# Will this change to a Trainium2 kernel pass its check?

The kernel runs 3 model parts in a row (falcon, hunyuan, whisper) on the 8 cores of one Trainium2 chip. It is written with Tile and Bass and kept as a source tree under src/, which a build step joins into one file. The check builds it, runs it in the instruction-level simulator with the race detector on, and compares the outputs with a reference. The source before the change passes.

## The change

~~~diff
--- a/src/hunyuan/ffn.py
+++ b/src/hunyuan/ffn.py
@@ -96,7 +96,7 @@
             if tt == 0:
                 k.outg[tt].share(k.exchange, o[:], "sent")
             else:
-                k.outg[tt].to_rank0(k.exchange, o[:], own=True, group="down")
+                k.outg[tt].to_rank0(k.exchange, o[:], own=True, group="rows")
     def settle(self):
         self.k.exchange.settle("down")
     def store(self, *tts):
--- a/src/schedule.py
+++ b/src/schedule.py
@@ -23,7 +23,7 @@
     down = Down(h)
     hunyuan.ffn_up(h, down, turn, load_next=lambda: load_whisper(w), load_between=lambda ap: load_k(w, ap))
     tiles = [*hunyuan.down_tiles(h), *whisper.receive_tiles(w)]
-    program.exchange.open(Block(tiles, 11 + 20))
+    program.exchange.open(Block(tiles, 11 + 21))
     whisper.take_rows(w, h.outg[0])
     whisper.start(w)
     whisper.to_x1(w, down)
--- a/src/whisper/loads.py
+++ b/src/whisper/loads.py
@@ -54,11 +54,11 @@
     co += [Load(k.w_coC, [(k.w_coC[64:128], wco[128:192])])]
     return [co, *([load] for load in k.w_cv.loads())]
 def up_weights(k):
+    k.w_up = weight(k, "w_up", UP, 2, frame="up")
+    return [k.w_up.loads()[0:2], k.w_up.loads()[2:3]]
+def last_weights(k):
     landed(k)
-    k.w_up = weight(k, "w_up", UP, 2, frame="up")
-    loads = k.w_up.loads()
-    return [loads[n : n + 2] for n in range(0, len(loads), 2)]
-def down_weights(k):
     k.w_down = weight(k, "w_down", D, 1, NM, frame="down")
-    return [[load] for load in k.w_down.loads()]
+    down = k.w_down.loads()
+    return [k.w_up.loads()[3:], down[0:2], down[2:3], down[3:4], down[4:5]]
 
--- a/src/whisper/plan.py
+++ b/src/whisper/plan.py
@@ -8,7 +8,7 @@
     co_projection, cross_mix, cross_norm, cross_out, cross_q, cross_q_tiles, cross_qc_tile, cross_scores,
     cross_exp, cross_max, cross_spread, cross_transpose, fold_cq, gather_cmix, spread_cq, swap_cq,
 )
-from src.whisper.loads import down_weights, late_weights, load_rest, up_weights
+from src.whisper.loads import last_weights, late_weights, load_rest, up_weights
 from src.whisper.mlp import exchange_partials, final_residual, gather_output, mlp, reduce_columns, up_bias
 from src.whisper.project import o_projection, residual, residual_columns
 from src.whisper.self_attn import (
@@ -94,32 +94,32 @@
     self_mix_transpose(k, (2,))
     self_mix(k, (2,))
     gather_mixC(k)
+    k.bg.loads += up_weights(k)
     k.res1 = residual(k, k.xb, 4, 0, "res1")
-    run("K10 K11 K20 K21")
+    half, total, rows = down.steps(2)
+    run("K10")
+    half()
+    run("K11 K20")
+    total()
+    run("K21")
+    rows()
     run("M0 norms")
     o_projection(k, lambda: run("T30 T31"), lambda: run("T40 K30"), lambda: run("K31"))
 def to_cross_mix(k, down):
     bg, run = k.bg, k.bg.run
+    down.settle()
     down.send(4)
-    bg.loads += up_weights(k)
-    steps = down.steps(2)
+    bg.loads += last_weights(k)
     run("T41")
     fold_cq(k)
     run("M2 K40")
     swap_k(k, 0, 4)
     run("K41")
     spread_cq(k)
-    steps.pop(0)()
-    run("T50 T51")
-    steps.pop(0)()
-    run("v_bias K50 K51")
-    steps.pop(0)()
-    down.deliver(2)
-    run("M4")
+    run("T50 T51 v_bias K50 K51 M4")
     bg.settle()
     swap_k(k, 4, 6)
-    down.settle()
-    bg.loads += down_weights(k)
+    down.deliver(2)
     cross_q(k, lambda: run("V00"))
     run("V01 V10")
     swap_cq(k)
~~~

## Review

Nothing has been printed yet except the change itself, which moves the group of the tile sent by Down, the block count in src/schedule.py, and the weight loads of whisper. In src/whisper/plan.py the settle of Down now precedes send 4. This look asks where tiles 3, 4 and 5 are finished and settled in the rest of that file.

~~~text
$ cat -n src/whisper/plan.py | sed -n '159,230p'
159	    cross_out(k)
160	    gather_cmix(k)
161	def to_output(k, down):
162	    run = k.bg.run
163	    for step in (*down.steps(3), *down.steps(4)):
164	        step()
165	    run("D50 D51")
166	    k.bg.settle()
167	    keep_warm(k, 4, 6)
168	    co_projection(k, lambda: keep_warm(k, 3, 3), lambda: keep_warm(k, 2, 3))
169	    hold(k.nc.sync, k.X2[:])
170	    down.store(0, 1, 2)
171	    final_residual(k)
172	    up_bias(k)
173	    run("D52")
174	    k.bg.settle()
175	    down.send(5)
176	    down.deliver(3)
177	    down.deliver(4)
178	    down.store(3, 4)
179	    keep_warm(k, 5, 6)
180	    mlp(k)
181	    exchange_partials(k)
182	    down.finish(5)
183	    down.store(5)
184	    k.exchange.settle("local")
185	    keep_warm(k, 9, 5)
186	    reduce_columns(k)
187	    gather_output(k)
~~~

Lines 176-183 of src/whisper/plan.py deliver tiles 3, 4 and 5. Open hazard: w_up moved earlier with its landed wait gone. What do landed and weight do?

~~~text
$ cat -n src/whisper/loads.py | sed -n '1,66p'
1	from src.common.base import BF, NC
2	from src.common.ordering import hold
3	from src.common.stream import Load
4	from src.common.vectors import rows_load, side_by_side
5	from src.common.weights import Weight, rows_along
6	from src.whisper.config import CW, D, NF, NK, NM, UP
7	from src.whisper.frames import AHEAD, load_frames
8	def weight(k, name, cols, per=None, n=NK, **how):
9	    return Weight(k, name, rows_along(k.ins[name][:, :], n), n, cols, per, **how)
10	def load_first(k):
11	    ins, early = k.ins, "early"
12	    k.w_qkv = [weight(k, "w_" + n, CW, frame=early) for n in "qkv"]
13	    k.w_ck = weight(k, "w_ck", 320, 5, frame=early)
14	    k.mem = {f: k.ahead(f"mem{f}", [128, D], BF) for f in range(AHEAD, NF)}
15	    k.w_cv = weight(k, "w_cv", 320, 5, frame=early)
16	    k.w_oO = k.ahead("w_oO", [128, NC, CW], BF)
17	    k.w_oC = k.ahead("w_oC", [128, 2, CW], BF)
18	    k.w_cq = weight(k, "w_cq", CW, frame=early)
19	    wo = ins["w_o"][:, :].rearrange("(i r) c -> r i c", r=320)
20	    mid = ins["w_o"][:, :].rearrange("(i r) c -> i r c", r=320)[:, 128:192].rearrange("i (s q) c -> i s (q c)", q=2)
21	    w_o = [Load(k.w_oO, [(k.w_oO[:, 0::2], wo[0:128]), (k.w_oO[:, 1::2], wo[192:320])])]
22	    w_o += [Load(k.w_oC, [(k.w_oC[:].rearrange("p q c -> p (q c)"), mid)])]
23	    w_qkv = [w.load(0) for w in k.w_qkv]
24	    k.rest = [w_o, [*load_frames(k, range(AHEAD, NF)), *k.w_cq.loads()]]
25	    k.first += [load.tile[:] for load in [*w_qkv, *k.w_ck.loads(), *w_o, *k.rest[1], *k.w_cv.loads()]]
26	    k.stream.section("whisper", [vectors(k), w_qkv])
27	def load_k(k, ap):
28	    k.stream.after_arrival("w_ck", k.w_ck.loads(), ap)
29	def load_rest(k):
30	    k.stream.section("whisper_rest", k.rest)
31	def vectors(k):
32	    rows = [
33	        ("rowsA", D, ("g_a", "b_a")), ("rowsB", D, ("g_c", "b_c", "g_m", "b_m")),
34	        ("rowsO", CW, ("b_o", "b_co", "b_down")), ("b_ck", 320, ("b_ck",)), ("b_cv", 320, ("b_cv",)),
35	        ("b_cq", CW, ("b_cq",)), ("b_up", UP, ("b_up",)),
36	    ]
37	    loads = []
38	    for name, width, inputs in rows:
39	        tile = k.ahead(name, [len(inputs), width], BF)
40	        setattr(k, name, tile)
41	        loads.append(rows_load(k, tile, inputs))
42	    k.b_qkv = k.ahead("b_qkv", [1, 3 * CW], BF)
43	    return loads + [side_by_side(k, k.b_qkv, ("b_q", "b_k", "b_v"), CW)]
44	def landed(k):
45	    for ap in k.first:
46	        hold(k.nc.sync, ap)
47	    k.first = []
48	def late_weights(k):
49	    k.w_coO = k.at("w_coO", [128, NC, CW], BF)
50	    k.w_coC = k.at("w_coC", [128, 4, CW], BF)
51	    k.nc.gpsimd.memset(k.w_coC[0:64], 0.0)
52	    wco = k.ins["w_co"][:, :].rearrange("(i r) c -> r i c", r=320)
53	    co = [Load(k.w_coO, [(k.w_coO[:, 0::2], wco[0:128])]), Load(k.w_coO, [(k.w_coO[:, 1::2], wco[192:320])])]
54	    co += [Load(k.w_coC, [(k.w_coC[64:128], wco[128:192])])]
55	    return [co, *([load] for load in k.w_cv.loads())]
56	def up_weights(k):
57	    landed(k)
58	    k.w_up = weight(k, "w_up", UP, 2, frame="up")
59	    loads = k.w_up.loads()
60	    return [loads[n : n + 2] for n in range(0, len(loads), 2)]
61	def down_weights(k):
62	    k.w_down = weight(k, "w_down", D, 1, NM, frame="down")
63	    return [[load] for load in k.w_down.loads()]
~~~

Lines 44-63 show landed holds nc.sync on each tile of k.first, w_up takes frame up and w_down frame down; no offset is printed. This look asks where the frames up and down, the keys part, recv, recv0 and others are placed.

~~~text
$ grep -rnE 'recv0|"part"|"recv|frame|Frame|Ring\(|"up"|kv_late|"t4"|"down"' src
src/hunyuan/plan.py:54:    k.recv = [k.at("recv0", [128, 8, SL], BF)]
src/hunyuan/plan.py:119:    k.recv += [k.at("recv", [128, 8, SL], BF, plus=2816 * i) for i in range(1, NT)]
src/hunyuan/ffn.py:10:    k.t4 = k.ring("t4", [128, 4, SL], F32, 2)
src/hunyuan/ffn.py:35:    ups = [k.bank("up", [128, 8, HALF], F32) for ht in range(HT)]
src/hunyuan/ffn.py:45:    up = k.bank("up", [128, 8, HALF], F32)
src/hunyuan/ffn.py:56:            key, plus = (("part", 0), ("part", 2816), ("part", 5632), ("recv", 0), ("recv0", 0), ("recv0", 0))[tt]
src/hunyuan/ffn.py:57:            self.parts[tt] = k.at(key, [128, D], BF, "part", plus=plus)
src/hunyuan/ffn.py:65:            k.exchange.broadcast(k.recv[tt][:], self.parts[tt][:], "down" if tt else "sent", **how)
src/hunyuan/ffn.py:79:            cell["t4"] = k.t4.next()
src/hunyuan/ffn.py:80:            nc.vector.tensor_tensor(cell["t4"][:], r[:, 0:4, :], r[:, 4:8, :], ALU.add)
src/hunyuan/ffn.py:84:            t4 = cell["t4"]
src/hunyuan/ffn.py:88:            t4, o = cell["t4"], k.o.next()
src/hunyuan/ffn.py:99:                k.outg[tt].to_rank0(k.exchange, o[:], own=True, group="down")
src/hunyuan/ffn.py:101:        self.k.exchange.settle("down")
src/whisper/mlp.py:10:    k.ups = [k.bank("up", [128, 2, T + 2], F32) for m in range(NM)]
src/whisper/mlp.py:88:    k.drain.run("down", [k.hid, k.w_down.chunks[-1][0]], last)
src/whisper/frames.py:8:def load_frames(k, fs):
src/whisper/frames.py:14:    k.stream.section("mem", [load_frames(k, range(AHEAD))])
src/whisper/frames.py:15:def turn_frames(k, f, half, ps):
src/whisper/frames.py:23:        copy(k.nc, ACT, turn_frames(k, f, half, ps), ps[:])
src/whisper/frames.py:24:def alloc_frames(k):
src/whisper/plan.py:128:    k.kv = "kv_late"
src/whisper/loads.py:7:from src.whisper.frames import AHEAD, load_frames
src/whisper/loads.py:12:    k.w_qkv = [weight(k, "w_" + n, CW, frame=early) for n in "qkv"]
src/whisper/loads.py:13:    k.w_ck = weight(k, "w_ck", 320, 5, frame=early)
src/whisper/loads.py:15:    k.w_cv = weight(k, "w_cv", 320, 5, frame=early)
src/whisper/loads.py:18:    k.w_cq = weight(k, "w_cq", CW, frame=early)
src/whisper/loads.py:24:    k.rest = [w_o, [*load_frames(k, range(AHEAD, NF)), *k.w_cq.loads()]]
src/whisper/loads.py:58:    k.w_up = weight(k, "w_up", UP, 2, frame="up")
src/whisper/loads.py:62:    k.w_down = weight(k, "w_down", D, 1, NM, frame="down")
src/whisper/background.py:6:from src.whisper.frames import AHEAD, alloc_frames, turn_frames
src/whisper/background.py:13:    alloc_frames(k)
src/whisper/background.py:21:            dst = turn_frames(k, f, half, pt)
src/whisper/context.py:10:        frames = dict(early=WHISPER_EARLY, up=WHISPER_UP, down=WHISPER_DOWN)
src/whisper/context.py:11:        memory = Memory(program.arena, WHISPER, WHISPER_KEPT, WHISPER_BANKS, **frames)
src/schedule.py:11:from src.whisper.frames import AHEAD, load_ahead, turn_ahead
src/common/arena.py:17:class Frame:
src/common/arena.py:45:    def __init__(self, arena, places, kept, banks, **frames):
src/common/arena.py:47:        self.kept = Frame(arena, kept)
src/common/arena.py:48:        self.frames = {name: Frame(arena, spans) for name, spans in frames.items()}
(67 lines in all)
~~~

Line 56 of src/hunyuan/ffn.py puts parts 4 and 5 at recv0, an open hazard, and src/whisper/context.py lines 10-11 name WHISPER_UP and WHISPER_DOWN as spans. This look asks which file sets those spans.

~~~text
$ grep -rnE 'WHISPER_(EARLY|UP|DOWN|KEPT)\b|^WHISPER|^HUNYUAN|HUNYUAN_KEPT' src
src/hunyuan/context.py:3:from src.common.layout import EARLY, HUNYUAN, HUNYUAN_BANKS, HUNYUAN_KEPT
src/hunyuan/context.py:7:        memory = Memory(program.arena, HUNYUAN, HUNYUAN_KEPT, HUNYUAN_BANKS, early=EARLY)
src/whisper/context.py:4:from src.common.layout import WHISPER, WHISPER_BANKS, WHISPER_DOWN, WHISPER_EARLY, WHISPER_KEPT, WHISPER_UP
src/whisper/context.py:10:        frames = dict(early=WHISPER_EARLY, up=WHISPER_UP, down=WHISPER_DOWN)
src/whisper/context.py:11:        memory = Memory(program.arena, WHISPER, WHISPER_KEPT, WHISPER_BANKS, **frames)
src/common/layout.py:31:HUNYUAN = dict(
src/common/layout.py:43:HUNYUAN_KEPT = [(E3, SHARED[0])]
src/common/layout.py:44:HUNYUAN_BANKS = dict(
src/common/layout.py:53:WHISPER = dict(
src/common/layout.py:58:WHISPER_EARLY = [(E1, R2), (E2, E3), (R4 + 9280, R4 + 17856)]
src/common/layout.py:59:WHISPER_UP = [(E1 + 7680, E1 + 17280), (E2 + 17280, E2 + 19840), (E2 + 3200, E2 + 5760)]
src/common/layout.py:60:WHISPER_DOWN = [(R2, R2 + 7680), (E2 + 5760, E2 + 10880)]
src/common/layout.py:61:WHISPER_BESIDE = [(R3, E2), (R1 + 7680, R1 + 16896), (R5, R5 + 11072), (R4 + 17856, R0), (R0 + 31744, R5),
src/common/layout.py:63:WHISPER_BEHIND = [(R1 + 16896, R1 + 25344)]
src/common/layout.py:64:WHISPER_TAIL = [(R1, R1 + 7680)]
src/common/layout.py:65:WHISPER_KEPT = WHISPER_BESIDE + WHISPER_BEHIND + WHISPER_TAIL
src/common/layout.py:66:WHISPER_BANKS = dict(
src/common/layout.py:82:    for kept in (FALCON_KEPT, HUNYUAN_KEPT + EARLY, WHISPER_KEPT + WHISPER_EARLY, WHISPER_UP + WHISPER_DOWN):
src/common/layout.py:96:    _apart("hunyuan's x beside its first stages", x + norm + first + EARLY + HUNYUAN_KEPT)
src/common/layout.py:99:    _apart("whisper's first weights beside hunyuan's ffn", ffn + HUNYUAN_KEPT + WHISPER_EARLY)
src/common/layout.py:103:    _apart("whisper's first stages beside hunyuan's down projection", down + HUNYUAN_KEPT + WHISPER_EARLY + WHISPER_BESIDE)
src/common/layout.py:104:    late = _of(WHISPER, memT=7680, w_coO=2560, w_coC=1280) + WHISPER_DOWN[:1]
src/common/layout.py:108:    _apart("whisper's x beside its own tiles", late + WHISPER_BESIDE + WHISPER_BEHIND + WHISPER_EARLY)
~~~

The grep points to src/common/layout.py: WHISPER_UP and WHISPER_DOWN are spans within E1, E2 and R2, lines 59-60, and WHISPER_EARLY has spans in E1 and E2 too, line 58. This look asks how the background units issue the loads and which weights K units read.

~~~text
$ cat -n src/whisper/background.py | sed -n '1,80p'
1	from src.common.base import ALU, BF, F32, block
2	from src.common.evacuate import ACT, DVE, copy, shift
3	from src.common.ordering import scoped
4	from src.common.planner import Background
5	from src.whisper.config import HF, NF, NK
6	from src.whisper.frames import AHEAD, alloc_frames, turn_frames
7	from src.whisper.vectors import vector_units
8	def background(k):
9	    clash = lambda pending, name: pending[:1] == "T" and name[0] not in "TD" and pending[1] == name[1]
10	    return Background(k.stream, kv_units(k), clash, lambda: k.last)
11	def kv_units(k):
12	    nc = k.nc
13	    alloc_frames(k)
14	    k.kn = k.keep("kn", [128, 2 * HF], BF)
15	    k.vn = k.keep("vn", [128, NF, 320], BF)
16	    k.b_ckf = k.keep("b_ckf", [128, 3])
17	    k.kv = "kv"
18	    def transpose(f, half):
19	        def unit():
20	            pt = k.bank("memT", [128, 5, 128], BF)
21	            dst = turn_frames(k, f, half, pt)
22	            return lambda: copy(nc, (DVE, ACT)[half], dst, pt[:])
23	        return unit
24	    def k_heads(f, n):
25	        cell = {}
26	        dst, bias = k.kn[:, block(NF * n + f)], k.b_ckf[:, n : n + 1]
27	        cols = slice(192 * n, 192 * n + 128)
28	        def multiply(half):
29	            of_mem = lambda a: k.memT[f][:, a, :]
30	            k.last = k.w_ck.stationary(nc, cell["ps"][:], of_mem, cols, range(5 * half, 5 * half + 5))
31	        def first():
32	            cell["ps"] = k.bank(k.kv, [128, 128], F32)
33	            multiply(0)
34	        def second():
35	            multiply(1)
36	            ps = cell["ps"]
37	            return lambda: shift(nc, (DVE, ACT)[n], dst, ps[:], bias)
38	        def whole():
39	            first()
40	            return second()
41	        return first, second, whole
42	    def k_middle(f):
43	        def unit():
44	            ps = k.bank(k.kv, [128, 128], F32)
45	            for a in range(NK):
46	                for b in range(2):
47	                    nc.tensor.matmul(
48	                        ps[64 * b : 64 * b + 64, :], lhsT=k.w_ck.row(a)[:, 128:192], rhs=k.memT[f + b][:, a, :],
49	                        start=a == 0, stop=a == NK - 1,
50	                    )
51	            def out():
52	                for b in range(2):
53	                    half = slice(64 * b, 64 * b + 64)
54	                    shift(nc, ACT, k.kco[0:64, block(f + b)], ps[half, :], k.b_ckf[half, 2:3])
55	            return out
56	        return unit
57	    def v_block(f):
58	        cell = {}
59	        def first():
60	            cell["ps"] = ps = k.bank(k.kv, [128, 320], F32)
61	            k.last = k.w_cv.moving(nc, ps[:], lambda a: k.memT[f][:, a, :], ts=range(0, 5))
62	        def second():
63	            ps = cell["ps"]
64	            k.last = k.w_cv.moving(nc, ps[:], lambda a: k.memT[f][:, a, :], ts=range(5, NK))
65	            return lambda: nc.vector.tensor_tensor(out=k.vn[:, f, :], in0=ps[:], in1=k.b_cvb[:], op=ALU.add)
66	        return [first, second]
67	    k_bias, norms, own, v_bias = vector_units(k)
68	    units = dict(k_bias=k_bias, norms=norms, own=own, v_bias=v_bias)
69	    for f in range(NF):
70	        v = v_block(f)
71	        for n in range(2):
72	            if f >= AHEAD:
73	                units[f"T{f}{n}"] = transpose(f, n)
74	            for part, unit in zip(("a", "b", ""), k_heads(f, n)):
75	                units[f"K{f}{n}{part}"] = unit
76	            units[f"V{f}{n}"] = v[n]
77	        if f % 2 == 0:
78	            units[f"M{f}"] = k_middle(f)
79	    return units
80	@scoped
~~~

Lines 24-66 answer it in part: K and M units read w_ck up to M4, V units read w_cv; the loads are issued in the Background of planner. This look asks how Frame places tiles in its spans and whether a later tile waits for the one below.

~~~text
$ cat -n src/common/arena.py | sed -n '1,70p'
1	from src.common.base import bytes_of
2	from src.common.layout import END
3	BANK = 2048
4	class Arena:
5	    def __init__(self, tc, stack):
6	        self.sbuf = stack.enter_context(tc.sbuf_pool(name="arena", bufs=1))
7	        self.psum = stack.enter_context(tc.psum_pool(name="banks", bufs=1))
8	        self.serial = 0
9	    def _name(self, name):
10	        self.serial += 1
11	        return f"{name}_{self.serial}"
12	    def tile(self, name, shape, dtype, offset):
13	        assert offset + bytes_of(shape, dtype) <= END, (name, shape, offset)
14	        return self.sbuf.tile(list(shape), dtype, name=self._name(name), offset=offset)
15	    def bank(self, name, shape, dtype, bank):
16	        return self.psum.tile(list(shape), dtype, name=self._name(name), offset=BANK * bank)
17	class Frame:
18	    def __init__(self, arena, spans):
19	        self.arena, self.spans = arena, [list(span) for span in spans]
20	    def take(self, size):
21	        for span in self.spans:
22	            if span[0] + size <= span[1]:
23	                span[0] += size
24	                return span[0] - size
25	        raise MemoryError(f"{size} bytes, left: {self.spans}")
26	    def tile(self, name, shape, dtype):
27	        return self.arena.tile(name, shape, dtype, self.take(bytes_of(shape, dtype)))
28	class Ring:
29	    def __init__(self, arena, name, shape, dtype, offset=0, n=1, banks=None):
30	        self.arena, self.name, self.shape, self.dtype = arena, name, shape, dtype
31	        self.offset, self.banks, self.turn = offset, banks, 0
32	        self.n = n if banks is None else len(banks)
33	    def next(self):
34	        k, self.turn = self.turn % self.n, self.turn + 1
35	        if self.banks is not None:
36	            return self.arena.bank(self.name, self.shape, self.dtype, self.banks[k])
37	        return self.arena.tile(self.name, self.shape, self.dtype, self.offset + k * bytes_of(self.shape, self.dtype))
38	class Turns:
39	    def __init__(self, tiles):
40	        self.tiles, self.turn = tiles, 0
41	    def next(self):
42	        self.turn += 1
43	        return self.tiles[(self.turn - 1) % len(self.tiles)]
44	class Memory:
45	    def __init__(self, arena, places, kept, banks, **frames):
46	        self.arena, self.places, self.banks = arena, places, banks
47	        self.kept = Frame(arena, kept)
48	        self.frames = {name: Frame(arena, spans) for name, spans in frames.items()}
49	        self.taken = dict.fromkeys(banks, 0)
50	    def at(self, key, shape, dtype, name=None, plus=0):
51	        return self.arena.tile(name or key, shape, dtype, self.places[key] + plus)
52	    def keep(self, name, shape, dtype, frame=None):
53	        return self.frame(frame).tile(name, shape, dtype)
54	    def frame(self, name):
55	        return self.kept if name is None else self.frames[name]
56	    def ring(self, key, shape, dtype, n=1, frame=None):
57	        if key in self.banks:
58	            return Ring(self.arena, key, shape, dtype, banks=self.banks[key])
59	        if key in self.places:
60	            return Ring(self.arena, key, shape, dtype, self.places[key], n)
61	        return Ring(self.arena, key, shape, dtype, self.frame(frame).take(n * bytes_of(shape, dtype)), n)
62	    def bank(self, key, shape, dtype, at=None, name=None):
63	        if at is None:
64	            banks = self.banks[key]
65	            at = banks[self.taken[key] % len(banks)]
66	            self.taken[key] += 1
67	        return self.arena.bank(name or key, shape, dtype, at)
~~~

Lines 17-27 of src/common/arena.py show first fit in spans, and arena.tile places by offset; whether an overlapping tile waits was not shown. This look asks for AHEAD, the sizes, the ahead function and the users of the early frame.

~~~text
$ grep -rnE 'AHEAD\b|def ahead|\.ahead\(|^(CW|D|HF|NF|NK|NM|UP|T|TC)\b.*=|^[A-Z, ]+ = |"P[01]"|alloc_frames|"early"|load_first|k\.first' src/whisper
src/whisper/config.py:2:T = 96
src/whisper/config.py:3:D = 1280
src/whisper/config.py:4:NK = 10
src/whisper/config.py:5:CW = 160
src/whisper/config.py:6:HF = 768
src/whisper/config.py:7:NF = 6
src/whisper/config.py:8:UP = 640
src/whisper/config.py:9:NM = 5
src/whisper/config.py:10:EPS = 1e-5
src/whisper/config.py:11:SCALE = 0.125
src/whisper/config.py:12:NA, NB, TC = 60, 36, 48
src/whisper/frames.py:7:AHEAD = 3
src/whisper/frames.py:12:    k.mem = {f: k.at(f"mem{f}", [128, D], BF) for f in range(AHEAD)}
src/whisper/frames.py:14:    k.stream.section("mem", [load_frames(k, range(AHEAD))])
src/whisper/frames.py:20:    k.memT[f] = k.keep(f"memT{f}", [128, NK, 128], BF, "early")
src/whisper/frames.py:24:def alloc_frames(k):
src/whisper/frames.py:25:    for f in range(AHEAD, NF):
src/whisper/frames.py:26:        k.memT[f] = k.at("memT", [128, NK, 128], BF, f"memT{f}", plus=2560 * (f - AHEAD))
src/whisper/loads.py:7:from src.whisper.frames import AHEAD, load_frames
src/whisper/loads.py:10:def load_first(k):
src/whisper/loads.py:11:    ins, early = k.ins, "early"
src/whisper/loads.py:14:    k.mem = {f: k.ahead(f"mem{f}", [128, D], BF) for f in range(AHEAD, NF)}
src/whisper/loads.py:16:    k.w_oO = k.ahead("w_oO", [128, NC, CW], BF)
src/whisper/loads.py:17:    k.w_oC = k.ahead("w_oC", [128, 2, CW], BF)
src/whisper/loads.py:24:    k.rest = [w_o, [*load_frames(k, range(AHEAD, NF)), *k.w_cq.loads()]]
src/whisper/loads.py:25:    k.first += [load.tile[:] for load in [*w_qkv, *k.w_ck.loads(), *w_o, *k.rest[1], *k.w_cv.loads()]]
src/whisper/loads.py:39:        tile = k.ahead(name, [len(inputs), width], BF)
src/whisper/loads.py:42:    k.b_qkv = k.ahead("b_qkv", [1, 3 * CW], BF)
src/whisper/loads.py:45:    for ap in k.first:
src/whisper/loads.py:47:    k.first = []
src/whisper/background.py:6:from src.whisper.frames import AHEAD, alloc_frames, turn_frames
src/whisper/background.py:13:    alloc_frames(k)
src/whisper/background.py:72:            if f >= AHEAD:
src/whisper/context.py:15:    def ahead(self, name, shape, dtype):
src/whisper/context.py:16:        tile = self.keep(name, shape, dtype, "early")
~~~

src/whisper/frames.py line 20 shows memT0-2 also taken from the early frame; the order against load_first was not printed. This look asks what the Tile library does with an old tile when a new one takes its offset.

~~~text
$ grep -rnE 'offset=|overlap|already released|stale|after.*release|released|use.after|evict' docs
(library or docs, not printed)
~~~

The grep over docs pointed to docs/trainium-docs/programming-models/02-tile.md lines 29-50, which describe tiles placed by offset and say waits are added at a first write. This look asks the exact rule for overlapping tiles: does allocation or the first write end the older tile?

~~~text
$ cat -n docs/trainium-docs/programming-models/02-tile.md | sed -n '26,86p'
(library or docs, not printed)
~~~

02-tile.md line 48 says a first write waits for the last use of earlier-written tiles that share its bytes. How send 4's read of recv0 is ordered is still open. A new hazard: k.first still lists the w_qkv tiles when landed moves to last_weights, after w_up chunks may overwrite them. What does hold in src/common/ordering.py issue: a read of the tile, or an order alone?

~~~text
$ cat -n src/common/ordering.py | sed -n '1,60p'
1	from concourse import mybir
2	def wait_for(tc, inst, after, reason):
3	    info = mybir.DependencyInfo(mybir.DependencyClass.Sync, mybir.DependencyReason.DATA)
4	    tc.add_manual_dep(inst.ins, after.ins.name, info, reason=reason)
5	def no_order(tc, inst, earlier, reason):
6	    tc.declare_no_dep(inst.ins, earlier if isinstance(earlier, str) else earlier.ins, reason=reason)
7	def hold(engine, ap):
8	    return engine.keepalive_nop([engine.lower_ap(ap)])
9	def under(nc, tag, emit):
10	    def run():
11	        with nc.named_scope(tag):
12	            return emit()
13	    return run
14	def scoped(stage):
15	    def run(k, *args, **kw):
16	        tag = stage.__name__ + "_".join(str(a) for a in args if isinstance(a, (int, str)))
17	        with k.nc.named_scope(tag):
18	            return stage(k, *args, **kw)
19	    return run
~~~

Lines 7-8 show hold issues keepalive_nop on the tile, a use in the engine's queue; landed on w_qkv after w_up's first writes would be a late use of covered tiles. Does src/common/planner.py issue bg.loads during run, before last_weights is reached?

~~~text
$ cat -n src/common/planner.py | sed -n '60,139p'
60	        for tag in o.opens:
61	            slot = self.slots[tag][self.turn[tag]]
62	            if slot is None:
63	                return None
64	            ready = max(ready, slot)
65	        return max(ready, self.clock.get(eng, 0.0))
66	    def _pick(self, avail):
67	        first, able = {}, {}
68	        for o in avail:
69	            found = [(s + cost, s, eng) for eng, (cost, _) in o.ways.items() if (s := self._start(o, eng)) is not None]
70	            if found:
71	                _, start, eng = min(found)
72	                able.setdefault(eng, []).append((start, o))
73	                first[eng] = min(first.get(eng, start), start)
74	        assert able, "planner: every available op waits for a PSUM bank, such as " + avail[0].name
75	        eng = min(first, key=first.get)
76	        start, o = min(
77	            ((start, o) for start, o in able[eng] if start <= first[eng] + 0.02), key=lambda so: (so[1].prio, so[1].seq)
78	        )
79	        return o, eng, start
80	    def run(self):
81	        waits, users, avail, held = {}, {}, [], {}
82	        for o in self.ops:
83	            pending = [d for d in o.deps if d.end is None]
84	            for d in pending:
85	                users.setdefault(d, []).append(o)
86	            if pending:
87	                waits[o] = len(pending)
88	            else:
89	                avail.append(o)
90	        self.ops = []
91	        while avail:
92	            o, eng, start = self._pick(avail)
93	            avail.remove(o)
94	            for tag in o.opens:
95	                turn = self.turn[tag]
96	                held[o, tag], self.slots[tag][turn] = turn, None
97	                self.turn[tag] = (turn + 1) % len(self.slots[tag])
98	            cost, emit = o.ways[eng]
99	            o.engine, o.end = eng, start + cost
100	            self.clock[eng] = o.end
101	            self.log.append((start, o.end, eng, o.name))
102	            o.last = emit()
103	            if o.pace:
104	                wait_for(self.tc, o.last, o.pace.last, "pacing")
105	            for opener, tag in o.closes:
106	                assert (opener, tag) in held, f"planner: {o.name} closes {opener.name}, which holds no bank"
107	                self.slots[tag][held.pop((opener, tag))] = o.end + SEM_US
108	            for u in users.get(o, ()):
109	                waits[u] -= 1
110	                if not waits[u]:
111	                    del waits[u]
112	                    avail.append(u)
113	        assert not waits, "planner: unreachable ops, such as " + next(iter(waits)).name
114	def in_order(words, jobs):
115	    for word in words.split():
116	        jobs[word[0]](*map(int, word[1:]))
117	class Background:
118	    def __init__(self, stream, units, clash, mark):
119	        self.stream, self.units, self.clash, self.mark = stream, units, clash, mark
120	        self.evacuate, self.pending = None, ""
121	        self.loads = []
122	    def run(self, names, load=True):
123	        for name in names.split():
124	            assert not self.clash(self.pending, name), (self.pending, name)
125	            with self.stream.nc.named_scope("bg_" + name):
126	                after = self.units.pop(name)()
127	            self.settle()
128	            self.evacuate, self.pending = after, name
129	            if self.loads and load:
130	                self.stream.behind(self.loads.pop(0), self.mark())
131	    def settle(self):
132	        if self.evacuate:
133	            self.evacuate()
134	        self.evacuate, self.pending = None, ""
~~~

Lines 122-130 answer it: a run unit with loads queued issues one group through stream.behind unless load is false, so K10 and K11 issue w_up chunks before last_weights calls landed. On which queue does src/common/stream.py start those loads: the one where hold stands?

~~~text
$ cat -n src/common/stream.py | sed -n '1,70p'
1	from typing import NamedTuple
2	from src.common.ordering import hold, wait_for
3	RING = 24
4	class Load(NamedTuple):
5	    tile: object
6	    parts: list
7	    queue: object = None
8	def rows_of(ap):
9	    return ap.rearrange("(o n) -> o n", o=1)
10	class Stream:
11	    def __init__(self, tc):
12	        self.tc, self.nc = tc, tc.nc
13	        self.ring = [tc.alloc_semaphore(f"stream{i}") for i in range(RING)]
14	        self.turn = 0
15	    def _sem(self):
16	        self.turn += 1
17	        return self.ring[(self.turn - 1) % RING]
18	    def section(self, name, plan):
19	        nc, sems = self.nc, [self._sem() for _ in plan]
20	        total = [16 * sum(len(load.parts) for load in group) for group in plan]
21	        done = {(sem, n): [load.tile for load in group] for sem, n, group in zip(sems, total, plan)}
22	        assert len({sem.num for sem, _ in done}) == len(done), "a section takes more semaphores than the ring has"
23	        with nc.named_scope("load_" + name), self.tc.tile_critical(name="load_" + name, done=done):
24	            for sem, group in zip(sems, plan):
25	                for load in group:
26	                    for out, src in load.parts:
27	                        (load.queue or nc.sync).dma_start(out=out, in_=src).then_inc(sem, 16)
28	    def plain(self, *loads, queue=None):
29	        last = None
30	        for load in loads:
31	            for out, src in load.parts:
32	                last = (load.queue or queue or self.nc.sync).dma_start(out=out, in_=src)
33	        return last
34	    def after_arrival(self, name, loads, ap):
35	        with self.nc.named_scope("load_" + name):
36	            hold(self.nc.sync, ap)
37	            self.plain(*loads)
38	    def behind(self, loads, inst):
39	        for n, load in enumerate(loads):
40	            first = self.plain(load)
41	            if n == 0:
42	                wait_for(self.tc, first, inst, "keep bulk loads out of the exchange's way")
~~~

Lines 28-42 answer it: behind starts w_up's DMAs on nc.sync, the engine that hold uses in landed. That keepalive_nop counts as a use of its tile is likely, not read in the library. Does the cycle on nc.sync between w_up's first write and the later hold on w_qkv decide the check, ahead of the unsettled recv0 source?

## Verdict

1. The change moves up_weights before K10 and landed into last_weights. Before, landed's holds on k.first, w_qkv included (loads.py 25, 44-47), preceded w_up's loads on nc.sync.
2. Now K10 and K11 issue w_up chunks 0-2 on nc.sync (planner.py 129-130, stream.py 28-42); landed's holds follow.
3. Place: chunk 0 starts at E1+7680, 2*640*2=2560 bytes (layout.py 59). Three w_qkv chunks take 10*160*2=3200 each; three memT take 2560 each, total 7680. By first fit (arena.py 17-27) w_q starts at E1+7680 if the memT are taken before load_first, otherwise w_v covers E1+6400 to E1+9600. That order was not read; both overlap chunk 0.
4. A first write waits for the last use of earlier-written tiles that share its bytes (02-tile.md 48). The later hold is likely such a use, so w_up's DMA waits for an instruction behind it in its own queue: a cycle at build.
5. Second hazard, open: parts 4 and 5 share recv0 (ffn.py 56). The settle at its old place covered send 4; now it precedes send 4, and D50 (plan.py 165) likely overwrites an unsettled source. The build would stop first.
6. Closed: weight chunks wait by first write, so allocating over w_oO early is harmless.
7. The cycle weighs most.

Forecast: deadlock.

## The check

~~~text
tile_stack_falcon_hunyuan_whisper.py: 52 modules, 3746 lines
E   concourse.bass_interp.DeadlockException: Deadlock detected!
E   Tile P0_903_18866 (needed by I-18867, InstActivation from src/common/softmax.py:7) is waiting for a slot of tag 'offset=88512 bytes=3072 bufs=1 align_bytes=32' of pool 'arena' (bufs=1); live tiles on the bytes of that tag's free slots: w_ck_670_13873.
E   Tile w_up_832_16485 (needed by I-16509, InstDMACopy from src/common/stream.py:32) is waiting for a slot of tag 'offset=78912 bytes=2560 bufs=1 align_bytes=32' of pool 'arena' (bufs=1); live tiles on the bytes of that tag's free slots: w_q_667_13870.
E   If tiles on the same bytes must be live at the same time, give one of them other bytes, for example with offset= or a larger ring window.
Core 0 deadlocked waiting for tile slot P0_903_18866 (space=SB, bytes=393216, tag=Some("offset=88512 bytes=3072 bufs=1 align_bytes=32_arena_95")) in I-18867
Core 0 deadlocked waiting for tile slot w_up_832_16485 (space=SB, bytes=327680, tag=Some("offset=78912 bytes=2560 bufs=1 align_bytes=32_arena_95")) in I-16509
(cores stuck: [0]; every core's waits and its program are in check.log)
1 failed
~~~

## Finding the cause

The build refused the kernel: w_up_832 at offset 78912, E1+7680, waits for w_q_667. The next question is where check.log lists what is stuck on w_q_667 and on the sync queue behind I-16509.

~~~text
$ grep -rnE 'w_q_667|w_up_832|I-16509|w_ck_670' check.log
6:Core 0, ins I-16510, InstDMACopy from src/common/stream.py:32 deadlocked waiting for instruction I-16509, InstDMACopy from src/common/stream.py:32 to start in instruction I-16510
1155:Core 0, ins I-20427, InstMatmult from src/common/tensor.py:7 deadlocked waiting for instruction I-16509, InstDMACopy from src/common/stream.py:32 to complete in instruction I-20427
1160:Core 0, ins I-20428, InstMatmult from src/common/tensor.py:7 deadlocked waiting for instruction I-16509, InstDMACopy from src/common/stream.py:32 to complete in instruction I-20428
1227:Core 0, ins I-20443, InstMatmult from src/common/tensor.py:7 deadlocked waiting for instruction I-16509, InstDMACopy from src/common/stream.py:32 to complete in instruction I-20443
1232:Core 0, ins I-20444, InstMatmult from src/common/tensor.py:7 deadlocked waiting for instruction I-16509, InstDMACopy from src/common/stream.py:32 to complete in instruction I-20444
1291:Core 0, ins I-20458, InstMatmult from src/common/tensor.py:7 deadlocked waiting for instruction I-16509, InstDMACopy from src/common/stream.py:32 to complete in instruction I-20458
1296:Core 0, ins I-20459, InstMatmult from src/common/tensor.py:7 deadlocked waiting for instruction I-16509, InstDMACopy from src/common/stream.py:32 to complete in instruction I-20459
1373:Core 0, ins I-20476, InstMatmult from src/common/tensor.py:7 deadlocked waiting for instruction I-16509, InstDMACopy from src/common/stream.py:32 to complete in instruction I-20476
1378:Core 0, ins I-20477, InstMatmult from src/common/tensor.py:7 deadlocked waiting for instruction I-16509, InstDMACopy from src/common/stream.py:32 to complete in instruction I-20477
1448:Core 0, ins I-20490, InstMatmult from src/common/tensor.py:7 deadlocked waiting for instruction I-16509, InstDMACopy from src/common/stream.py:32 to complete in instruction I-20490
1453:Core 0, ins I-20491, InstMatmult from src/common/tensor.py:7 deadlocked waiting for instruction I-16509, InstDMACopy from src/common/stream.py:32 to complete in instruction I-20491
4716:Core 0, ins I-21476, BassTilePoolBoundary (release boundary of pool arena) from src/main.py:11 deadlocked waiting for instruction I-16509, InstDMACopy from src/common/stream.py:32 to complete in instruction I-21476
8136:Core 0, ins I-22553, BassTileRelease from test_sim_stack_falcon_hunyuan_whisper.py::865 deadlocked waiting for instruction I-16509, InstDMACopy from src/common/stream.py:32 to complete in instruction I-22553
10600:Core 0 deadlocked waiting for tile slot w_up_832_16485 (space=SB, bytes=327680, tag=Some("offset=78912 bytes=2560 bufs=1 align_bytes=32_arena_95")) in instruction I-16509
20292:I-13910:  SP DMACopy no_sync_deps=[I-13909] out=[sym_ap(w_q_667_13870)] in=[sym_ap(whisper_w_q)] queue=qSPDynamicHW mode=Copy oob_is_err=True cce_op=AluOpType.bypass single_packet=False ant_dge_precooked=True  update:S[stream16]+=16 layer=timed_kernel/load_whisper
[cut]
~~~

check.log line 10600 shows I-16509 waiting for the tile slot of w_up_832, and line 20292 shows an SP DMA writing w_q_667; the later user of w_q was not in those lines. Which instructions come from src/common/ordering.py line 8 in the stuck list, and with what numbers?

~~~text
$ grep -rnE 'from src/common/ordering.py:8 deadlocked' check.log
7:Core 0, ins I-16514, InstNoOp from src/common/ordering.py:8 deadlocked waiting for instruction I-16510, InstDMACopy from src/common/stream.py:32 to start in instruction I-16514
9:Core 0, ins I-16709, InstNoOp from src/common/ordering.py:8 deadlocked waiting for instruction I-16528, InstDMACopy from src/common/stream.py:32 to start in instruction I-16709
10:Core 0, ins I-16710, InstNoOp from src/common/ordering.py:8 deadlocked waiting for instruction I-16709, InstNoOp from src/common/ordering.py:8 to start in instruction I-16710
11:Core 0, ins I-16711, InstNoOp from src/common/ordering.py:8 deadlocked waiting for instruction I-16710, InstNoOp from src/common/ordering.py:8 to start in instruction I-16711
12:Core 0, ins I-16712, InstNoOp from src/common/ordering.py:8 deadlocked waiting for instruction I-16711, InstNoOp from src/common/ordering.py:8 to start in instruction I-16712
13:Core 0, ins I-16713, InstNoOp from src/common/ordering.py:8 deadlocked waiting for instruction I-16712, InstNoOp from src/common/ordering.py:8 to start in instruction I-16713
14:Core 0, ins I-16714, InstNoOp from src/common/ordering.py:8 deadlocked waiting for instruction I-16713, InstNoOp from src/common/ordering.py:8 to start in instruction I-16714
15:Core 0, ins I-16715, InstNoOp from src/common/ordering.py:8 deadlocked waiting for instruction I-16714, InstNoOp from src/common/ordering.py:8 to start in instruction I-16715
16:Core 0, ins I-16716, InstNoOp from src/common/ordering.py:8 deadlocked waiting for instruction I-16715, InstNoOp from src/common/ordering.py:8 to start in instruction I-16716
17:Core 0, ins I-16717, InstNoOp from src/common/ordering.py:8 deadlocked waiting for instruction I-16716, InstNoOp from src/common/ordering.py:8 to start in instruction I-16717
18:Core 0, ins I-16718, InstNoOp from src/common/ordering.py:8 deadlocked waiting for instruction I-16717, InstNoOp from src/common/ordering.py:8 to start in instruction I-16718
19:Core 0, ins I-16719, InstNoOp from src/common/ordering.py:8 deadlocked waiting for instruction I-16718, InstNoOp from src/common/ordering.py:8 to start in instruction I-16719
20:Core 0, ins I-16720, InstNoOp from src/common/ordering.py:8 deadlocked waiting for instruction I-16719, InstNoOp from src/common/ordering.py:8 to start in instruction I-16720
21:Core 0, ins I-16721, InstNoOp from src/common/ordering.py:8 deadlocked waiting for instruction I-16720, InstNoOp from src/common/ordering.py:8 to start in instruction I-16721
22:Core 0, ins I-16722, InstNoOp from src/common/ordering.py:8 deadlocked waiting for instruction I-16721, InstNoOp from src/common/ordering.py:8 to start in instruction I-16722
23:Core 0, ins I-16723, InstNoOp from src/common/ordering.py:8 deadlocked waiting for instruction I-16722, InstNoOp from src/common/ordering.py:8 to start in instruction I-16723
[cut]
~~~

check.log lines 9-34 show the holds I-16709 to I-16734 queued behind I-16510 and I-16528, the DMAs after I-16509, which fits landed after w_up's loads. Does wait_inc's text in lib/concourse/tile.py also leave send 4's source at recv0 unguarded?

~~~text
$ cat -n lib/concourse/tile.py | sed -n '727,806p'
(library or docs, not printed)
~~~

wait_inc's text says that a wait on a local_sem= slot holds back what this core afterwards writes to a source listed under acquire_for_writing, so recv0 stays a separate suspicion after the cycle. This patch puts landed back before w_up's chunks. Does the build then order nc.sync, and does the run pass?

The message names w_up_832 at offset 78912, E1+7680, whose DMA I-16509 waits for w_q_667 to be released. In the changed src/whisper/loads.py landed(k) stands in last_weights, whereas up_weights allocates w_up and its first three chunk loads are issued on nc.sync behind K10 and K11. landed issues hold on nc.sync for each tile of k.first, w_q among them, and check.log lines 9-34 show these no-ops I-16709 to I-16734 queued behind the DMAs. A tile's first write waits for the last use of earlier-written tiles that share its bytes, and w_q's last use is then a hold later in the same queue. The DMA and the hold wait on each other. The line that set it off is the landed(k) call moved from up_weights to last_weights.

~~~diff
--- a/src/whisper/loads.py
+++ b/src/whisper/loads.py
@@ -54,10 +54,10 @@
     co += [Load(k.w_coC, [(k.w_coC[64:128], wco[128:192])])]
     return [co, *([load] for load in k.w_cv.loads())]
 def up_weights(k):
+    landed(k)
     k.w_up = weight(k, "w_up", UP, 2, frame="up")
     return [k.w_up.loads()[0:2], k.w_up.loads()[2:3]]
 def last_weights(k):
-    landed(k)
     k.w_down = weight(k, "w_down", D, 1, NM, frame="down")
     down = k.w_down.loads()
     return [k.w_up.loads()[3:], down[0:2], down[2:3], down[3:4], down[4:5]]
~~~

The build likely orders every load, because the holds on w_qkv now precede w_up's first writes on nc.sync. The run may still report a race at recv0, where part 5 overwrites the source of send 4 without a settle between them; otherwise the outputs likely match the reference.

~~~text
tile_stack_falcon_hunyuan_whisper.py: 52 modules, 3746 lines
E   concourse.bass_interp.DeadlockException: Deadlock detected!
E   Tile part_923_19548 (needed by I-19564, InstTensorCopy from src/common/evacuate.py:4) is waiting for a slot of tag 'offset=152160 bytes=2816 bufs=1 align_bytes=32' of pool 'arena' (bufs=1); all of that tag's slots are held by part_816_16387.
E   Tile warm_931_19608 (needed by I-19609, InstMatmult from src/common/tensor.py:16) is waiting for a slot of tag 'offset=6144 bytes=2048 bufs=1 align_bytes=32' of pool 'banks' (bufs=1); all of that tag's slots are held by dn_925_19557.
E   If the tiles on a line above must be live at the same time, raise bufs= for their tag or give some of them another tag.
E   If tiles on the same bytes must be live at the same time, give one of them other bytes, for example with offset= or a larger ring window.
Core 0 deadlocked waiting for tile slot part_923_19548 (space=SB, bytes=360448, tag=Some("offset=152160 bytes=2816 bufs=1 align_bytes=32_arena_95")) in I-19564
Core 0 deadlocked waiting for tile slot warm_931_19608 (space=PSUM, bytes=262144, tag=Some("offset=6144 bytes=2048 bufs=1 align_bytes=32_banks_98")) in I-19609
(cores stuck: [0]; every core's waits and its program are in check.log)
1 failed
~~~

The first cycle is gone: the build now stops at part_923 at offset 152160, R1+25344, held by part_816, which is the pair of parts 4 and 5 at recv0. This patch adds a settle between send 4 and D50. Does the kernel then build and pass?

The message names part_923 at offset 152160, R1+25344, which is recv0, held by part_816. src/hunyuan/ffn.py line 56 puts parts 4 and 5 there, and the copy of D50 in to_output is the first write of part 5. Exchange.settle names the sources of a group in acquire_for_writing, a use of part 4. The change moved down.settle() ahead of down.send(4), so it covers sends 1 to 3; the next settle of group down is the one in Exchange.close. Part 4 is therefore in use until close, which follows send 5, and send 5 needs D50. The warm tile in bank 3 waits behind the same D units. The line that set it off is the down.settle() moved ahead of down.send(4).

~~~diff
--- a/src/whisper/plan.py
+++ b/src/whisper/plan.py
@@ -157,6 +157,7 @@
     cross_spread(k)
     cross_mix(k, [(1, 5)], last=True)
     cross_out(k)
+    down.settle()
     gather_cmix(k)
 def to_output(k, down):
     run = k.bg.run
~~~

The build likely completes: the settle before gather_cmix counts send 4 alone and releases part 4 ahead of D50, while send 5 and the rows group settle at close. The run likely passes with outputs matching the reference.

~~~text
tile_stack_falcon_hunyuan_whisper.py: 52 modules, 3747 lines
Relative error of output 0 in the simulator: 4.741e-03
Relative error of output 1 in the simulator: 5.486e-03
Relative error of output 2 in the simulator: 7.074e-03
1 passed
~~~

The fix was run again with one part left out at a time (lines of the changed kernel):
- src/whisper/loads.py:57: not needed, the check passes without it.
- src/whisper/loads.py:60: needed; without it: E   concourse.bass_interp.DeadlockException: Deadlock detected!
- src/whisper/plan.py:160: needed; without it: E   concourse.bass_interp.DeadlockException: Deadlock detected!

What is left of the fix, which passes:

~~~diff
--- a/src/whisper/loads.py
+++ b/src/whisper/loads.py
@@ -57,7 +57,6 @@
     k.w_up = weight(k, "w_up", UP, 2, frame="up")
     return [k.w_up.loads()[0:2], k.w_up.loads()[2:3]]
 def last_weights(k):
-    landed(k)
     k.w_down = weight(k, "w_down", D, 1, NM, frame="down")
     down = k.w_down.loads()
     return [k.w_up.loads()[3:], down[0:2], down[2:3], down[3:4], down[4:5]]
--- a/src/whisper/plan.py
+++ b/src/whisper/plan.py
@@ -157,6 +157,7 @@
     cross_spread(k)
     cross_mix(k, [(1, 5)], last=True)
     cross_out(k)
+    down.settle()
     gather_cmix(k)
 def to_output(k, down):
     run = k.bg.run
~~~

## Why

Two cycles stopped the build. First, landed's holds on nc.sync, w_q's among them, had moved behind w_up's first loads, while w_up_832 waited for w_q_667 on its bytes. With landed back ahead of those loads (src/whisper/loads.py), that message was gone and part_923 (part 5) waited for part_816 (part 4) at recv0, since down.settle() had moved ahead of send 4. Adding only a settle before gather_cmix (src/whisper/plan.py) then let the check pass; without it a deadlock returned.

The verdict held; the first try slipped in leaving recv0 as a possible race of the run, where the build deadlocked.

In these runs the build stopped where landed's holds followed w_up's first loads or no settle of send 4 preceded part 5's first write, and the check passed with that settle earlier and those holds earlier or absent.

Read before the verdict: src/whisper/plan.py:159-230, src/whisper/loads.py:1-66, src/whisper/background.py:1-80, src/common/arena.py:1-70, docs/trainium-docs/programming-models/02-tile.md:26-86, src/common/ordering.py:1-60, src/common/planner.py:60-139, src/common/stream.py:1-70.
